# Will this change to a Trainium2 kernel pass its check?

The kernel runs 3 model parts in a row (nomic, lumina, bloom560) on the 8 cores of one Trainium2 chip. It is written with Tile and Bass and kept as a source tree under src/, which a build step joins into one file. The check builds it, runs it in the instruction-level simulator with the race detector on, and compares the outputs with a reference. The source before the change passes.

## The change

~~~diff
--- a/src/nomic/ffn.py
+++ b/src/nomic/ffn.py
@@ -33,31 +33,29 @@
         out.append((ps, core.pe.by(core.last_matmul)))
     return out
 def sibling(core, exchange, ready):
-    t = core.t
+    t, marks = core.t, []
     core.stream.need(core.nc.tensor, "n_wd")
     ready.wait(core.nc.tensor)
-    marks = []
     for j, (ps, done) in enumerate(_down(core, SIB, MAIN, 0, True)):
         marks.append(copy_out(core, j, t["n_part_main"][:, HALF * j:HALF * (j + 1)], ps, done))
         core.banks.slot[j].give(marks[-1])
-    main = exchange.post("n_rs_main", lambda r: [(r ^ 1, t["n_rs_main"][:, :], t["n_part_main"][:, :])], marks)
-    marks = []
-    core.n_rests = _down(core, RESTS, 2 * REST, 2, True)
+    return exchange.post("n_rs_main", lambda r: [(r ^ 1, t["n_rs_main"][:, :], t["n_part_main"][:, :])], marks)
+def rests(core):
+    t, marks = core.t, []
+    core.n_rests = _down(core, RESTS, 2 * REST, 0, True)
     for j, (ps, done) in enumerate(core.n_rests):
         marks.append(copy_out(core, j, t["n_part_rest"][REST:2 * REST, HALF * j:HALF * (j + 1)], ps[REST:2 * REST, :], done))
-    rest = exchange.post("n_rs_rest", lambda r: [(r ^ 1, t["n_rs_rest"][:, :], t["n_part_rest"][REST:2 * REST, :])], marks)
-    return main, rest
-def own(core, main_came, rest_came):
-    t, pe, c = core.t, core.nc.tensor, core.c
-    mains = _down(core, OWN, MAIN, 0, False)
-    out = []
-    for rows, halves, came, name in ((MAIN, mains, main_came, "main"), (REST, core.n_rests, rest_came, "rest")):
-        came.wait(pe)
-        for j, (ps, _) in enumerate(halves):
-            cols = slice(HALF * j, HALF * (j + 1))
-            ident = c["ident"][0:rows, 0:rows]
-            pairs = [(ident, t[f"n_x1_{name}"][0:rows, cols]), (ident, t[f"n_rs_{name}"][0:rows, cols])]
-            accumulate(core, ps[0:rows, :], pairs, start=False, skip_group_check=name == "rest")
-        out.append(([ps[0:rows, :] for ps, _ in halves], core.pe.by(core.last_matmul)))
-    return out
+    return marks
+def share_rests(core, exchange, marks):
+    t = core.t
+    return exchange.post("n_rs_rest", lambda r: [(r ^ 1, t["n_rs_rest"][:, :], t["n_part_rest"][REST:2 * REST, :])], marks)
+def own(core, name, came):
+    t, pe, rows = core.t, core.nc.tensor, MAIN if name == "main" else REST
+    halves = _down(core, OWN, MAIN, 2, False) if name == "main" else core.n_rests
+    came.wait(pe)
+    for j, (ps, _) in enumerate(halves):
+        cols, ident = slice(HALF * j, HALF * (j + 1)), core.c["ident"][0:rows, 0:rows]
+        pairs = [(ident, t[f"n_x1_{name}"][0:rows, cols]), (ident, t[f"n_rs_{name}"][0:rows, cols])]
+        accumulate(core, ps[0:rows, :], pairs, start=False, skip_group_check=name == "rest")
+    return [ps[0:rows, :] for ps, _ in halves], core.pe.by(core.last_matmul)
 
--- a/src/nomic/finish.py
+++ b/src/nomic/finish.py
@@ -11,7 +11,7 @@
         cols = slice(HALF * j, HALF * (j + 1))
         mark = core.dve.by(v.scalar_tensor_tensor(mid[0:rows, cols], halves[j], mo.mean(rows), t["n_rows"][0:rows, 2, cols],
                                                   core.alu.subtract, core.alu.mult))
-        core.banks.slot[2 * n + j].give(mark)
+        core.banks.slot[2 - 2 * n + j].give(mark)
     mark.wait(v)
     inv.wait(v)
     return core.dve.by(v.scalar_tensor_tensor(y[0:rows, :], mid[0:rows, :], mo.inv(rows), t["n_rows"][0:rows, 3, :],
--- a/src/nomic/flow.py
+++ b/src/nomic/flow.py
@@ -106,19 +106,21 @@
     fold = l_fold.Fold(core, mod_came)
     hid = n_ffn.hidden(core, marks, came, fold.between)
     b_cache.load_keys(core, [core.pe.mark()])
-    main_came, rest_came = n_ffn.sibling(core, exchange, hid)
+    main_came = n_ffn.sibling(core, exchange, hid)
     core.pin_table()
     x1.wait(pe)
-    main, rest = n_ffn.own(core, main_came, rest_came)
-    fed = core.pe.mark()
-    y_main = n_fin.normalize(core, 0, MAIN, "main", *main)
+    y_main = n_fin.normalize(core, 0, MAIN, "main", *n_ffn.own(core, "main", main_came))
     l_fold.gate_rows(core, 0)
     xn = l_hand.normalize(core, y_main)
+    rests = n_ffn.rests(core)
+    own = l_hand.turn(core, (core.banks.slot[4], core.banks.slot[6]), xn)
+    near, far = l_hand.share(core, exchange, own)
+    rest_came = n_ffn.share_rests(core, exchange, rests)
     l_fold.biases(core, False)
-    own = l_hand.turn(core, (core.banks.slot[4], core.banks.slot[0]), xn)
-    near, far = l_hand.share(core, exchange, own)
     l_fold.biases(core, True)
     l_fold.gate_rows(core, 1)
+    rest = n_ffn.own(core, "rest", rest_came)
+    fed = core.pe.mark()
     y_rest = n_fin.normalize(core, 1, REST, "rest", *rest)
     lefts = [main_came.left, rest_came.left, *(m.left for m in arrived)]
     core.l_padded = l_att.surround(core, exchange, [*core.now(), *lefts])
--- a/src/nomic/plan.py
+++ b/src/nomic/plan.py
@@ -50,10 +50,10 @@
     f.take("n_xhat_rest", [REST, D], BF16)
     h = Region(core, F2, P, (N_FFN, N_FFN))
     h.take("n_silu", [128, 2, UNIT], BF16)
-    m = Region(core, h.at, P, (N_FIN, N_FIN))
-    m.take("n_mid_main", [128, D], F32)
-    m.take("n_mid_rest", [REST, D], F32)
-    h.take("n_hidT", [128, FT, UNIT], BF16)
+    h.take("n_hidT", [128, FT, UNIT], BF16, (N_FFN, N_FIN))
     h.take("n_part_main", [128, D], BF16, (N_FFN, N_FIN))
     h.take("n_part_rest", [2 * REST, D], BF16, (N_FFN, N_FIN))
+    h.life = (N_FIN, N_FIN)
+    h.take("n_mid_main", [128, D], F32)
+    h.take("n_mid_rest", [REST, D], F32)
 
~~~

## Review

The change reorders the feed-forward reduction in src/nomic/ffn.py, moves bank slots in src/nomic/finish.py and moves tiles in src/nomic/plan.py. What do the lines of src/nomic/ffn.py before the change show about the bank slots that _down takes?

~~~text
$ cat -n src/nomic/ffn.py | sed -n '1,64p'
1	from src.common.glu import copy_out, first_tiles, tile
2	from src.common.mm import accumulate
3	from src.common.sems import Ring, Slot
4	from src.nomic.config import BLOCK, D, FT, KD, MAIN, REST, UNIT
5	HALF = D // 2
6	FIRST = 4
7	OWN, SIB, RESTS = slice(0, MAIN), slice(MAIN, 2 * MAIN), slice(2 * MAIN, UNIT)
8	def _tile(core, m):
9	    t, dests = core.t, []
10	    for first, n, at in ((0, MAIN, 0), (MAIN, REST, 2 * MAIN)):
11	        cols = t["n_hidT"][:, m, at:at + 2 * n].rearrange("p (i j) -> p i j", j=n)
12	        dests.append((cols, lambda view, a=first, n=n: view.rearrange("p (i j) -> p i j", j=BLOCK)[:, :, a:a + n]))
13	    cols = slice(128 * m, 128 * (m + 1))
14	    return [*([t[name][:, k, cols] for k in range(KD)] for name in ("n_wg", "n_wu")), dests]
15	def hidden(core, ready, came, between):
16	    t, pe = core.t, core.nc.tensor
17	    core.stream.need(pe, "n_wg", "n_wu")
18	    core.glu_banks = core.banks.ring(4, 5, 6, 7)
19	    silu = Ring(Slot(t["n_silu"][:, i, :]) for i in range(2))
20	    parts = [(marks, [t["n_x1T"][:, s, k, :] for k in range(KD)], BLOCK, range(FIRST)) for s, marks in enumerate((ready, (came,)))]
21	    mark = first_tiles(core, core.banks.ring(4, 5, 6, 7, 0, 1, 2, 3), [_tile(core, m) for m in range(FIRST)], parts, silu)
22	    rhs = [t["n_x1T"][:, :, k, :] for k in range(KD)]
23	    for m in range(FIRST, FT):
24	        mark = tile(core, *_tile(core, m)[:2], rhs, UNIT, silu, _tile(core, m)[2])
25	        between(m)
26	    return mark
27	def _down(core, which, rows, first, close):
28	    t, pe, out = core.t, core.nc.tensor, []
29	    for j in range(2):
30	        cols = slice(HALF * j, HALF * (j + 1))
31	        ps = core.banks.slot[first + j].take(pe)[0:rows, 0:HALF]
32	        accumulate(core, ps, [(t["n_hidT"][:, k, which], t["n_wd"][:, k, cols]) for k in range(FT)], stop=close)
33	        out.append((ps, core.pe.by(core.last_matmul)))
34	    return out
35	def sibling(core, exchange, ready):
36	    t = core.t
37	    core.stream.need(core.nc.tensor, "n_wd")
38	    ready.wait(core.nc.tensor)
39	    marks = []
40	    for j, (ps, done) in enumerate(_down(core, SIB, MAIN, 0, True)):
41	        marks.append(copy_out(core, j, t["n_part_main"][:, HALF * j:HALF * (j + 1)], ps, done))
42	        core.banks.slot[j].give(marks[-1])
43	    main = exchange.post("n_rs_main", lambda r: [(r ^ 1, t["n_rs_main"][:, :], t["n_part_main"][:, :])], marks)
44	    marks = []
45	    core.n_rests = _down(core, RESTS, 2 * REST, 2, True)
46	    for j, (ps, done) in enumerate(core.n_rests):
47	        marks.append(copy_out(core, j, t["n_part_rest"][REST:2 * REST, HALF * j:HALF * (j + 1)], ps[REST:2 * REST, :], done))
48	    rest = exchange.post("n_rs_rest", lambda r: [(r ^ 1, t["n_rs_rest"][:, :], t["n_part_rest"][REST:2 * REST, :])], marks)
49	    return main, rest
50	def own(core, main_came, rest_came):
51	    t, pe, c = core.t, core.nc.tensor, core.c
52	    mains = _down(core, OWN, MAIN, 0, False)
53	    out = []
54	    for rows, halves, came, name in ((MAIN, mains, main_came, "main"), (REST, core.n_rests, rest_came, "rest")):
55	        came.wait(pe)
56	        for j, (ps, _) in enumerate(halves):
57	            cols = slice(HALF * j, HALF * (j + 1))
58	            ident = c["ident"][0:rows, 0:rows]
59	            pairs = [(ident, t[f"n_x1_{name}"][0:rows, cols]), (ident, t[f"n_rs_{name}"][0:rows, cols])]
60	            accumulate(core, ps[0:rows, :], pairs, start=False, skip_group_check=name == "rest")
61	        out.append(([ps[0:rows, :] for ps, _ in halves], core.pe.by(core.last_matmul)))
62	    return out
~~~

Lines 27 to 61 of src/nomic/ffn.py show _down taking slots first+j, with sibling on 0 and 1 and rests on 2 and 3, and own reusing 0 and 1 for main. What order do the calls of src/nomic/flow.py have, and who uses fed and lefts?

~~~text
$ cat -n src/nomic/flow.py | sed -n '76,155p'
76	    turned = rope.flush()
77	    for kt in tiles:
78	        n_qkv.value(core, vring, kt)
79	        next(maxima)()
80	    turned.wait(pe)
81	    came.left.wait(v)
82	    att.spread_pair("n_pair")
83	    att.take((0, 2), (4, 5, 6), 7)
84	    free = [*core.now(), came.left]
85	    n_in.up(core, free)
86	    l_in.modulation(core)
87	    small(core)
88	    att.open()
89	    core.act.mark().wait(pe)
90	    att.run()
91	    arrived = n_att.send(core, exchange, att.scaled)
92	    core.stream.quiet(arrived[-1])
93	    n_in.down(core, free)
94	    tiles = n_out.begin(core, arrived)
95	    core.params.turn(core.banks.slot[4])
96	    core.params.ready.wait(act)
97	    scond = l_mod.condition(core)
98	    core.pin_table()
99	    l_prep.turn(core, core.banks.ring(5, 6), core.dve.mark())
100	    tiles = n_out.project(core, tiles, arrived)
101	    l_mod.matvec(core, range(5), scond)
102	    marks = n_out.normalize(core, tiles)
103	    came = n_out.send(core, exchange, marks)
104	    mod_came = l_mod.share(core, exchange, l_mod.matvec(core, range(5, 9), scond))
105	    x1 = n_out.natural(core)
106	    fold = l_fold.Fold(core, mod_came)
107	    hid = n_ffn.hidden(core, marks, came, fold.between)
108	    b_cache.load_keys(core, [core.pe.mark()])
109	    main_came, rest_came = n_ffn.sibling(core, exchange, hid)
110	    core.pin_table()
111	    x1.wait(pe)
112	    main, rest = n_ffn.own(core, main_came, rest_came)
113	    fed = core.pe.mark()
114	    y_main = n_fin.normalize(core, 0, MAIN, "main", *main)
115	    l_fold.gate_rows(core, 0)
116	    xn = l_hand.normalize(core, y_main)
117	    l_fold.biases(core, False)
118	    own = l_hand.turn(core, (core.banks.slot[4], core.banks.slot[0]), xn)
119	    near, far = l_hand.share(core, exchange, own)
120	    l_fold.biases(core, True)
121	    l_fold.gate_rows(core, 1)
122	    y_rest = n_fin.normalize(core, 1, REST, "rest", *rest)
123	    lefts = [main_came.left, rest_came.left, *(m.left for m in arrived)]
124	    core.l_padded = l_att.surround(core, exchange, [*core.now(), *lefts])
125	    y_came = n_fin.gather(core, exchange, [y_main, y_rest, *far])
126	    core.l_units = l_ffn.Units(core)
127	    banks = core.banks.ring(0, 1, 2, 3)
128	    core.kt_ready = [b_cache.turn(core, banks, two) for two in range(8)][-2:]
129	    core.stream.hold(*far)
130	    core.l_units.load(7, [fed, *lefts])
131	    l_in.out_projection(core, core.kt_ready)
132	    core.l_units.load(2, [*core.kt_ready, *lefts])
133	    return own, near, far, y_came
~~~

What do the lines of src/nomic/plan.py show about the region that holds n_hidT, n_part_main, n_part_rest and the mid tiles, and about the lives of the tiles?

~~~text
$ cat -n src/nomic/plan.py | sed -n '1,75p'
1	from src.common.arena import Region
2	from src.common.core import BF16, F32
3	from src.common.layout import A, F1, F2, P, P_FOLDED, P_MOD, W, WO
4	from src.common.norms import Moments
5	from src.common.stages import L_OUT, N_ATT, N_FFN, N_FIN, N_OUT, N_PREP, N_QKV
6	from src.nomic.config import BLOCK, D, FT, HEADS, KD, OWN, REST, T, UNIT
7	def place(core):
8	    w = Region(core, W, A, (N_PREP, N_FFN))
9	    w.take("n_wqkv", [128, 3, KD, 64 * HEADS], BF16, (N_PREP, N_QKV))
10	    w.take("n_wo", [128, KD, D], BF16, (N_PREP, N_OUT))
11	    w.take("n_wg", [128, KD, FT * 128], BF16)
12	    Region(core, P_FOLDED, P_MOD, (N_PREP, N_QKV)).take("n_wB", [128, KD, 128], BF16)
13	    s = Region(core, w.at, A, (N_QKV, N_ATT))
14	    s.take("n_KA", [128, T], BF16)
15	    s.take("n_QA", [128, OWN], BF16)
16	    core.t["n_att_at"] = s
17	    u = Region(core, WO, F2, (N_ATT, N_FFN))
18	    u.take("n_wu", [128, KD, FT * 128], BF16)
19	    u.take("n_wd", [128, FT, D], BF16)
20	    a = Region(core, A, F1, (N_PREP, N_FIN))
21	    a.take("n_rows", [128, 4, D], BF16)
22	    a.take("n_x_main", [128, D], BF16, (N_PREP, N_OUT))
23	    a.take("n_x_rest", [REST, D], BF16, (N_PREP, N_OUT))
24	    core.t["n_mo"] = [Moments(a, f"n_mo{i}", 2) for i in range(2)]
25	    a.take("n_mixT", [128, KD, BLOCK], BF16, (N_ATT, N_OUT))
26	    a.take("n_mixA", [128, OWN], BF16, (N_ATT, N_OUT))
27	    a.take("n_mixB", [64, OWN], BF16, (N_ATT, N_OUT))
28	    a.take("n_x1_main", [128, D], BF16, (N_OUT, N_FIN))
29	    a.take("n_x1_rest", [REST, D], BF16, (N_OUT, N_FIN))
30	    a.take("n_x1T", [128, 2, KD, BLOCK], BF16, (N_OUT, N_FFN))
31	    a.take("n_rs_main", [128, D], BF16, (N_FFN, N_FIN))
32	    a.take("n_rs_rest", [REST, D], BF16, (N_FFN, N_FIN))
33	    e = Region(core, F1, F2 + 1024, (N_PREP, N_QKV))
34	    e.take("n_xT", [128, 2, KD, OWN], BF16)
35	    e.take("n_tabT", [128, 2, T], BF16)
36	    core.t["n_rope_at"] = Region(core, e.at, e.at + 4608, (N_QKV, N_QKV))
37	    e.take("n_x_nat", [128, 10, D + 256], BF16, (N_PREP, N_PREP))
38	    e.at += 1024 + 2560
39	    e.take("n_cs", [128, 2, 10, 32], BF16, (N_PREP, N_PREP))
40	    k = Region(core, F2 + 1024, P, (N_PREP, N_ATT))
41	    k.take("n_KT", [128, HEADS, T], BF16)
42	    k.take("n_QT", [128, HEADS, OWN], BF16)
43	    k.take("n_V", [128, T // 128, HEADS, 128], BF16)
44	    core.t["n_sums_at"] = Region(core, k.at, P, (N_QKV, N_ATT))
45	    f = Region(core, F1, WO, (N_FIN, L_OUT))
46	    f.take("n_y_main", [128, D], BF16)
47	    f.take("n_y_rest", [REST, D], BF16)
48	    f.life = (N_OUT, N_OUT)
49	    f.take("n_xhat_main", [128, D], BF16)
50	    f.take("n_xhat_rest", [REST, D], BF16)
51	    h = Region(core, F2, P, (N_FFN, N_FFN))
52	    h.take("n_silu", [128, 2, UNIT], BF16)
53	    m = Region(core, h.at, P, (N_FIN, N_FIN))
54	    m.take("n_mid_main", [128, D], F32)
55	    m.take("n_mid_rest", [REST, D], F32)
56	    h.take("n_hidT", [128, FT, UNIT], BF16)
57	    h.take("n_part_main", [128, D], BF16, (N_FFN, N_FIN))
58	    h.take("n_part_rest", [2 * REST, D], BF16, (N_FFN, N_FIN))
~~~

Lines 51 to 58 of src/nomic/plan.py put the mid tiles over n_hidT before the change, and after it n_hidT lives to N_FIN and the mid tiles follow n_part_rest. n_wd at line 19 still ends at N_FFN. Open hazards: overlap above the new mid offsets, n_wd overwritten early, slots 0 to 3 and 4 and 6 blocking. Where are the other Regions placed?

~~~text
$ grep -rnE 'Region\(|^(A|F1|F2|P|W|WO|P_[A-Z]+|[A-Z0-9_, ]+) = |N_FIN|N_FFN|L_PREP' src
src/bloom/config.py:1:B, D, FF, E, PAST = 16, 1024, 4096, 64, 512
src/bloom/config.py:2:KD = D // 128
src/bloom/config.py:3:FT = FF // 8 // 128
src/bloom/config.py:4:EPS = 1e-05
src/bloom/config.py:5:VECTORS = ("g_a", "b_a", "g_m", "b_m", "b_o")
src/bloom/config.py:6:SCALE = 0.125
src/bloom/config.py:7:ABH = ("core_a", "core_b", "hbm")
src/bloom/config.py:8:SHARDS = {
src/bloom/plan.py:4:from src.common.stages import B_ATT, B_FFN, END, L_ATT, L_FFN, L_OUT, L_QKV, N_FIN, N_PREP
src/bloom/plan.py:7:    Region(core, KEYS, F1, (L_QKV, B_ATT)).take("b_KT", [128, B, PAST], BF16)
src/bloom/plan.py:8:    Region(core, P, P + 16384, (L_ATT, B_ATT)).take("b_V", [128, B, 2, 256], BF16)
src/bloom/plan.py:9:    Region(core, WO, WO + 18432, (N_FIN, N_FIN)).take("b_K", [128, B, 2, 256], BF16)
src/bloom/plan.py:10:    Region(core, P_WORK, P_WORK + 6144, (L_FFN, END)).take("b_wqkv", [128, 3, KD, 128], BF16)
src/bloom/plan.py:11:    a = Region(core, P_WORK + 9216, S, (L_FFN, END))
src/bloom/plan.py:16:    Region(core, F1, WO, (L_FFN, END)).take("b_wd", [128, FT, D], BF16)
src/bloom/plan.py:17:    c = Region(core, F2 + 6144 + 3072 + 6528, P, (L_FFN, END))
src/bloom/plan.py:48:    e = Region(core, F2 + 6144, F2 + 15744, (B_FFN, END))
src/bloom/attention.py:6:TOP, SUM, INV, NEW, SLOPE = range(5)
src/schedule.py:32:    region = Region(core, LOW, W, (N_PREP, END))
src/common/stages.py:1:(N_PREP, N_QKV, N_ATT, N_OUT, N_FFN, N_FIN, L_QKV, L_ATT, L_OUT, L_FFN, L_FIN, B_ATT, B_FFN, END) = range(14)
src/common/arena.py:4:BASE, TOP = LOW, 229368
src/common/core.py:6:F32, BF16 = mybir.dt.float32, mybir.dt.bfloat16
src/common/banks.py:3:F32, BF16 = mybir.dt.float32, mybir.dt.bfloat16
src/common/banks.py:4:BANK = 512
src/common/consts.py:6:E = 64
src/common/consts.py:7:STAGING = WO + 33664
src/common/consts.py:43:    staged = _load(core, Region(core, STAGING, STAGING + 2560, (N_PREP, N_PREP)), "const", narrow, core.stream)
src/common/layout.py:1:LOW, W, A, F1, WO, F2, P, S, END = 16512, 26624, 70400, 101248, 109568, 146432, 169728, 226304, 229368
src/common/layout.py:2:P_FOLDED = P + 13824
src/common/layout.py:3:P_MOD = P_FOLDED + 6912
src/common/layout.py:4:P_WORK = P_MOD + 12288
src/common/layout.py:5:P_TABLES = P_MOD + 27648
src/common/layout.py:6:FFN_STATE = WO
src/common/layout.py:7:KEYS = F1 - 16384
src/common/attention.py:7:SCALE = 0.125
src/common/attention.py:8:MAXROW = slice(64, 65)
src/common/attention.py:9:EARLY = 3
src/common/attention.py:10:SPARE = 4
src/common/attention.py:11:SOON = (1, 3, 5)
src/common/attention.py:12:LAG, RESUME = 2, 5
(128 lines in all)
~~~

src/common/layout.py lines 1 to 7 give F2 = 146432 and P = 169728. The Region of b_K, WO to WO+18432, has N_FIN. Lines 106 to 122 of src/nomic/flow.py call l_fold for the gates and biases. Which files make up src?

~~~text
$ wc -l src/*
     1 src/NAME
    97 src/bloom/attention.py
    40 src/bloom/cache.py
    14 src/bloom/config.py
    25 src/bloom/flow.py
    41 src/bloom/norm.py
    67 src/bloom/out.py
    49 src/bloom/plan.py
    28 src/bloom/qkv.py
   206 src/build.py
    25 src/common/arena.py
   208 src/common/attention.py
    24 src/common/banks.py
    51 src/common/consts.py
    44 src/common/core.py
    88 src/common/exchange.py
    67 src/common/glu.py
     3 src/common/heads.py
     7 src/common/layout.py
    14 src/common/mm.py
    38 src/common/norms.py
    39 src/common/params.py
    93 src/common/rope.py
    36 src/common/sems.py
     1 src/common/stages.py
    26 src/common/stream.py
    20 src/common/topology.py
    24 src/lumina/attention.py
    16 src/lumina/config.py
   102 src/lumina/ffn.py
    25 src/lumina/finish.py
    97 src/lumina/flow.py
    68 src/lumina/fold.py
    28 src/lumina/handover.py
    28 src/lumina/inputs.py
    27 src/lumina/mod.py
    86 src/lumina/out_proj.py
    76 src/lumina/plan.py
    23 src/lumina/prep.py
    28 src/lumina/qkv.py
     8 src/main.py
    27 src/nomic/attention.py
    16 src/nomic/config.py
    62 src/nomic/ffn.py
    25 src/nomic/finish.py
   133 src/nomic/flow.py
    45 src/nomic/inputs.py
    69 src/nomic/out_proj.py
    58 src/nomic/plan.py
    41 src/nomic/prep.py
    31 src/nomic/qkv.py
    50 src/schedule.py
  2545 total
~~~

The listing shows src/lumina/fold.py. Which banks do gate_rows and biases take and give?

~~~text
$ cat -n src/lumina/fold.py | sed -n '1,68p'
1	from src.common.heads import PAIR, SINGLE
2	from src.common.mm import accumulate
3	from src.common.sems import Ring, Slot
4	from src.lumina import mod
5	from src.lumina.config import KD, KX
6	PARTS = ((slice(0, 2), PAIR, 0), (slice(0, 2), SINGLE, 256), (slice(2, 3), slice(0, 192), 384))
7	class Fold:
8	    FIRST = 4
9	    def __init__(self, core, came):
10	        self.core, self.came = core, came
11	        self.ring = Ring(Slot(core.t["l_fold"][:, i, :, :]) for i in range(2))
12	    def between(self, m):
13	        core = self.core
14	        if m == self.FIRST:
15	            core.mod_ready = mod.vectors(core, self.came)
16	            for eng in (core.nc.scalar, core.nc.vector):
17	                core.stream.need(eng, "l_wraw")
18	        if 0 < m - self.FIRST <= KX:
19	            self._weights(m - self.FIRST - 1)
20	    def _weights(self, k):
21	        core, t, v = self.core, self.core.t, self.core.nc.vector
22	        raw, plus = t["l_wraw"], t["l_plus"]
23	        tmp = self.ring.next()
24	        tmp.take(core.nc.scalar)
25	        mark = core.on_act(tmp.view, raw[:, :, KX + k, :], "Copy", (core.mod_ready,), scale=plus[:, 0, KX + k:KX + k + 1])
26	        mark.wait(v)
27	        for n, heads, at in PARTS:
28	            low, high = raw[:, n, k, heads], tmp.view[:, n, heads]
29	            out = t["l_wf"][:, k, at:at + (heads.stop - heads.start) * (n.stop - n.start)].rearrange("p (n c) -> p n c", n=n.stop - n.start)
30	            mark = core.dve.by(v.scalar_tensor_tensor(out, low, plus[:, 0, k:k + 1], high, core.alu.mult, core.alu.add))
31	        tmp.give(mark)
32	def biases(core, single):
33	    t, pe = core.t, core.nc.tensor
34	    raw, mod0 = t["l_wraw"], t["l_modb"]
35	    if not single:
36	        core.stream.need(pe, "l_wraw")
37	        core.mod_ready.wait(pe)
38	        core.banks.slot[6].take(pe)
39	    ps = core.banks.slot[6].view
40	    for n in range(2):
41	        rows, col, heads = (slice(64 * n, 64 * (n + 1)), 2, SINGLE) if single else (slice(0, 128), n, PAIR)
42	        accumulate(core, ps[rows, col:col + 1], [(raw[:, n, k, heads], mod0[:, k:k + 1]) for k in range(KD)])
43	    if single:
44	        _kept(core, ps)
45	    else:
46	        accumulate(core, ps[0:1, 64:256], [(mod0[:, k:k + 1], raw[:, 2, k, :]) for k in range(KD)])
47	def _kept(core, ps):
48	    t, v = core.t, core.nc.vector
49	    core.pe.by(core.last_matmul).wait(v)
50	    gains = [core.params.col(f"l_gain{m}") for m in range(3)]
51	    mark = core.dve.by(v.tensor_copy(t["l_bias"][:, 0, :], ps[:, 0:3]))
52	    core.dve.by(v.tensor_copy(t["l_vbias"][:, :], ps[0:1, 64:256]))
53	    mark.wait(v)
54	    for m in range(3):
55	        last = core.dve.by(v.tensor_mul(t["l_bias"][:, 1, m:m + 1], t["l_bias"][:, 0, m:m + 1], gains[m]))
56	    core.banks.slot[6].give(last)
57	    last.wait(core.nc.scalar)
58	def gate_rows(core, n):
59	    t, pe = core.t, core.nc.tensor
60	    j, out = ((2, t["l_m2"]), (5, t["l_m5"]))[n]
61	    for q in range(3):
62	        bank = core.banks.slot[(5, 7)[q % 2]]
63	        ps = bank.take(pe)
64	        for i in range(4):
65	            col = KD * j + 4 * q + i
66	            lhsT = t["l_modb"][:, col:col + 1].to_broadcast([128, 128])
67	            inst = core.nc.tensor.matmul(ps[:, 128 * i:128 * (i + 1)], lhsT=lhsT, rhs=core.c["ident"], start=True, stop=True)
68	        bank.give(core.on_act(out[:, 512 * q:512 * (q + 1)], ps, "Copy", (core.pe.by(inst),)))
~~~

The listing shows src/lumina/handover.py. Which banks does turn use and give back, and what does share wait for there?

~~~text
$ cat -n src/lumina/handover.py | sed -n '1,28p'
1	from src.common.banks import half_words
2	from src.common.glu import copy_out
3	from src.common.mm import transposes
4	from src.common.norms import halved, scaled, scales, stats
5	from src.lumina.config import BLOCK, EPS, KX
6	def normalize(core, y_ready):
7	    t, v = core.t, core.nc.vector
8	    mo, y = t["l_mo"][0], halved(t["n_y_main"][:, :], 2)
9	    moved = scales(core, mo, 128, EPS, stats(core, mo, 128, y, [y_ready]))
10	    return [scaled(core, mo, 128, out, in_, moved, j == 0) for j, (out, in_) in enumerate(zip(halved(t["l_xn"][:, :], 2), y))]
11	def turn(core, banks, ready):
12	    t, pe, v = core.t, core.nc.tensor, core.nc.vector
13	    marks = []
14	    for j, (bank, mark) in enumerate(zip(banks, ready)):
15	        ks = slice(KX // 2 * j, KX // 2 * (j + 1))
16	        ps = half_words(bank.take(pe))[:, 0:KX // 2 * BLOCK].rearrange("p (k c) -> p k c", c=BLOCK)
17	        mark.wait(pe)
18	        done = core.pe.by(transposes(core, [(ps[:, k - ks.start, :], t["l_xn"][:, 128 * k:128 * (k + 1)]) for k in range(ks.start, ks.stop)]))
19	        marks.append(copy_out(core, j == 0, t["l_xnT"][:, 0, ks, :], ps, done))
20	        bank.give(marks[-1])
21	    return marks
22	def share(core, exchange, ready):
23	    x = core.t["l_xnT"]
24	    def moves(slots):
25	        return lambda r: [(r ^ s, x[:, s, :, :], x[:, 0, :, :]) for s in slots]
26	    near = exchange.post("l_xnT_pair", moves((1,)), ready), exchange.post("l_xnT_near", moves((2, 3)), ready)
27	    far = exchange.post("l_xnT_far", moves((4, 5)), [near[1].left]), exchange.post("l_xnT_last", moves((6, 7)))
28	    return near, far
~~~

Which tiles does src/lumina/plan.py place, at which offsets and in which stages, above F2 and over n_wd?

~~~text
$ cat -n src/lumina/plan.py | sed -n '1,76p'
1	from src.common.arena import Region
2	from src.common.core import BF16, F32
3	from src.common.layout import END, F1, F2, FFN_STATE, KEYS, P, P_FOLDED, P_MOD, P_TABLES, P_WORK, S, W, WO
4	from src.common.norms import Moments
5	from src.common.stages import L_ATT, L_FFN, L_FIN, L_OUT, L_QKV, N_ATT, N_FFN, N_FIN, N_OUT, N_PREP, N_QKV
6	from src.lumina.config import BLOCK, D, EARLY, FT, HEADS, KD, KX, MODS, NEXT, PAIR, T
7	def place(core, low):
8	    w = Region(core, W, W + 9 * 6144, (L_QKV, L_FFN))
9	    for i in range(9):
10	        w.take(f"l_kept{i}" if i < 2 else f"l_unit{i - 2}", [128, 3072], BF16)
11	    w = Region(core, FFN_STATE + 18432, F2, (L_FFN, L_FFN))
12	    for i in range(7, 10):
13	        w.take(f"l_unit{i}", [128, 3072], BF16)
14	    Region(core, WO, F2, (L_QKV, L_OUT)).take("l_wo", [128, KD, D], BF16)
15	    Region(core, P, P_FOLDED, (N_PREP, N_FFN)).take("l_wraw", [128, 3, KD, 64 * HEADS], BF16)
16	    Region(core, P_FOLDED, P_MOD, (N_FFN, L_QKV)).take("l_wf", [128, KX, 3 * 64 * HEADS], BF16)
17	    Region(core, P_MOD, P_TABLES, (N_PREP, N_OUT)).take("l_wmod", [128, KD, MODS * 128], BF16)
18	    low.take("l_cs", [128, 2, T // 128, 32], BF16)
19	    e = Region(core, P_TABLES, S, (N_PREP, N_ATT))
20	    e.take("l_nat", [128, T // 128, 256], BF16)
21	    Region(core, P_TABLES, S, (N_FFN, L_ATT)).take("l_m2", [128, D], BF16)
22	    e.life = (N_QKV, L_QKV)
23	    e.take("l_tabT", [128, 2, T], BF16)
24	    low.take("l_m5", [128, D], BF16)
25	    Region(core, P_WORK, S, (N_FFN, N_FFN)).take("l_fold", [128, 2, 3, 64 * HEADS], F32)
26	    Region(core, P_WORK, S, (N_FIN, N_FIN)).take("l_xn", [128, D // 2], BF16)
27	    Region(core, P_MOD, P_WORK, (N_FIN, L_QKV)).take("l_xnT", [128, 8, KX, BLOCK], BF16)
28	    core.t["l_rope_at"] = Region(core, P_WORK, P_TABLES, (L_QKV, L_QKV))
29	    core.t["l_att_at"] = Region(core, P_WORK, P_WORK + 12800, (L_ATT, L_ATT))
30	    o = Region(core, P_WORK, P_WORK + 10400, (L_OUT, L_OUT))
31	    o.take("l_xn2", [128, D], BF16)
32	    o.at += 3072
33	    Region(core, o.at, S, (L_FIN, L_FIN)).take("l_gated_y", [128, 512], F32)
34	    o.take("l_h2T_own", [128, KD, BLOCK], BF16, (L_OUT, L_FFN))
35	    e = Region(core, P + 16384, P_WORK, (L_OUT, L_FIN))
36	    e.take("l_h2b", [128, KD, NEXT], BF16)
37	    e.take("l_x2b", [128, 8, NEXT], F32)
38	    e.take("l_bparts", [128, 1024], BF16)
39	    e.take("b_oparts", [128, 1024], BF16)
40	    e.take("l_x2b_own", [128, 8, NEXT], F32)
41	    e.take("l_h2b_own", [128, KD, NEXT], BF16)
42	    e.life = (L_FFN, L_FIN)
43	    e.take("l_hidb", [128, EARLY, NEXT], BF16)
44	    e.take("l_silu", [128, 2, PAIR + NEXT], BF16)
45	    core.t["spare"] = e
46	    s = Region(core, S, END, (N_PREP, L_FIN))
47	    s.take("l_scond", [128, KD], BF16)
48	    s.take("l_modc", [128, MODS], F32)
49	    s.take("l_modT", [128, 8, MODS], F32)
50	    s.take("l_plus", [128, 2, KD], F32)
51	    s.take("l_modb", [128, 8 * MODS], BF16)
52	    s.take("l_bias", [128, 2, 3], F32)
53	    s.take("l_vbias", [1, 64 * HEADS], BF16)
54	    s.take("l_ones", [1, 128], BF16)
55	    core.t["l_mo"] = [Moments(s, f"l_mo{i}", 4) for i in range(2)]
56	    core.t["small"] = s
57	    a = Region(core, F2, P, (L_QKV, L_ATT))
58	    a.take("l_KT", [128, HEADS, T], BF16)
59	    a.take("l_QT", [128, HEADS, T], BF16)
60	    a.take("l_V", [128, T // 128, HEADS, 128], BF16)
61	    a.life = (L_ATT, L_OUT)
62	    a.take("l_mixA", [128, T], BF16)
63	    a.take("l_mixB", [64, T], BF16)
64	    Region(core, F1 + 3072, WO, (L_QKV, L_OUT)).take("l_mixT", [128, KD, BLOCK], BF16)
65	    Region(core, F1 + 6144, WO, (L_QKV, L_ATT)).take("l_QA", [128, T], BF16)
66	    Region(core, W + 9 * 6144, KEYS, (L_QKV, L_ATT)).take("l_KA", [128, T], BF16)
67	    b = Region(core, F2, P, (L_OUT, L_FIN))
68	    b.take("l_x2", [128, D], F32)
69	    b.life = (L_OUT, L_FFN)
70	    b.take("l_h2T", [128, KD, BLOCK], BF16)
71	    b.take("l_H", [128, KD, PAIR + NEXT], BF16)
72	    g = Region(core, FFN_STATE, FFN_STATE + 18432, (L_FFN, L_FIN))
73	    g.take("l_rs", [128, D], BF16)
74	    g.take("l_y", [128, D], BF16)
75	    g.take("l_hidT", [128, FT, PAIR], BF16)
76	    g.take("l_part", [128, D], BF16)
~~~

The change moves the post of n_rs_rest behind the share of the handover. How do post, left and wait work in src/common/exchange.py, and which semaphores do they use?

~~~text
$ cat -n src/common/exchange.py | sed -n '1,80p'
1	from concourse import bass
2	from src.common.sems import Mark
3	from src.common.topology import RANKS, address, die, engine_masks, rank_of
4	ROWS = 4
5	def _ones(masks):
6	    return sum(bin(m).count("1") for m in masks)
7	def _start(ap):
8	    return ap.start_partition() if str(ap.space).endswith("SB") or "SBUF" in str(ap.space) else 0
9	def _pieces(dst, src, engine, engines):
10	    at = (_start(dst) or _start(src)) // ROWS
11	    runs = sorted(range(engine, src.shape[0] // ROWS, engines), key=lambda j: ((at + j) >> 4, (at + j) & 7))
12	    first = len(runs) * engine // 16 % len(runs)
13	    return [([src[ROWS * j:ROWS * (j + 1)]], dst[ROWS * j:ROWS * (j + 1)]) for j in runs[first:] + runs[:first]]
14	class Post:
15	    def __init__(self, count, left, moves, after, only):
16	        self.count, self.left, self.after, self.only = count, left, after, only
17	        self.moves = [moves(r) for r in range(RANKS)]
18	        self._spread(16)
19	        if not self._even():
20	            self._spread(min(_ones([m]) for masks in self.masks for m in masks))
21	            assert self._even(), (self.came, self.own)
22	        count.n += max(self.came)
23	        left.n += max(self.own)
24	        self.mark = Mark(count, count.n)
25	        self.mark.left = Mark(left, left.n)
26	    def _spread(self, most):
27	        self.masks = [engine_masks(r, [(m[0], m[2].shape[0] // ROWS) for m in self.moves[r]], most, self.only) for r in range(RANKS)]
28	        self.own = [_ones(masks) for masks in self.masks]
29	        self.came = [0] * RANKS
30	        for moves, masks in zip(self.moves, self.masks):
31	            for (to, _, _), mask in zip(moves, masks):
32	                self.came[to] += _ones([mask])
33	    def _even(self):
34	        return len(set(self.came) - {0}) == 1 and len(set(self.own) - {0}) == 1
35	    def emit(self, pool, arm):
36	        r = rank_of(arm)
37	        for m in self.after:
38	            pool.wait_ge(m.count.sem, m.n)
39	        batch = []
40	        for (to, dst, src), mask in sorted(zip(self.moves[r], self.masks[r]), key=lambda m: die(m[0][0]) == die(r)):
41	            pa = address(arm, to)
42	            to_core = dict(rid=pa.rid, pnc=pa.pnc, write_sem=self.count.sem)
43	            if len(self.moves[r]) > 1:
44	                batch.append(bass.RemoteDMATransfer(dma_engine_mask=mask, srcs=[src], dsts=[bass.Dst(dst, **to_core)]))
45	                continue
46	            engines = [e for e in range(16) if mask >> e & 1]
47	            for i, e in enumerate(engines):
48	                pieces = [(s, [bass.Dst(d, **to_core)]) for s, d in _pieces(dst, src, i, len(engines))]
49	                batch.append(bass.RemoteDMATransfer(dma_engine_mask=1 << e, pieces=pieces))
50	        if batch:
51	            pool.remote_dma_fused(batch, local_sem=self.left.sem)
52	        else:
53	            pool.sem_inc(self.left.sem, max(self.own))
54	        if not self.came[r]:
55	            pool.sem_inc(self.count.sem, max(self.came))
56	class Chore:
57	    def __init__(self, count, build, after):
58	        self.count, self.build, self.after = count, build, after
59	        count.n += 1
60	        self.mark = Mark(count, count.n)
61	    def emit(self, pool, arm):
62	        for m in self.after:
63	            pool.wait_ge(m.count.sem, m.n)
64	        self.build(pool).then_inc(self.count.sem, 1)
65	class Exchange:
66	    def __init__(self, core):
67	        self.core, self.items = core, []
68	    def post(self, name, moves, after=(), only=None, left=None):
69	        p = Post(self.core.count(name), self.core.count((left or name) + "_left"), moves, list(after), only)
70	        self.items.append(p)
71	        p.mark.own = p.after
72	        return p.mark
73	    def chore(self, build, after=()):
74	        c = Chore(self.core.pool, build, list(after))
75	        self.items.append(c)
76	        return c.mark
77	    def emit(self):
78	        pool = self.core.nc.gpsimd
79	        counts = {id(p.left): p.left for p in self.items if isinstance(p, Post)}
80	        for arm in pool.switch_core_id(n=256):
~~~

src/lumina/fold.py lines 35 to 56 hold slot 6 from biases(False) to _kept, gate_rows uses 5 and 7, handover.turn gives its banks back, src/common/exchange.py waits the marks of after in post order. To be closed: mid tiles at the new offsets over older tiles. Which sizes does src/nomic/config.py give?

~~~text
$ cat -n src/nomic/config.py | sed -n '1,16p'
1	T, D, FF, E = 1280, 768, 3072, 64
2	KD = D // 128
3	HEADS = 3
4	MAIN, REST = 128, 32
5	BLOCK = MAIN + REST
6	OWN = 4 * BLOCK
7	UNIT = 2 * BLOCK
8	FT = FF // 2 // 128
9	EPS = 1e-05
10	def block_of(rank):
11	    return 4 * (rank % 2) + rank // 2
12	AB, ABH = ("core_a", "core_b"), ("core_a", "core_b", "hbm")
13	SHARDS = {
14	    "nomic_w_q": (None, AB), "nomic_w_k": (None, AB), "nomic_w_v": (None, AB),
15	    "nomic_w_gate": (None, "hbm"), "nomic_w_up": (None, "hbm"), "nomic_w_down": ("hbm", None),
16	}
~~~

src/nomic/config.py gives UNIT 320 and FT 12, so n_hidT takes 12*320*2 = 7680 bytes. src/lumina/plan.py lines 57 to 60 put l_KT, l_QT and l_V over F2, where hidT, parts and mid tiles lie. The next stage starts in src/lumina/flow.py. Which waits stand ahead of its first writes to l_KT, l_QT and l_V, and which of own, near and far does it use?

~~~text
$ cat -n src/lumina/flow.py | sed -n '1,60p'
1	from functools import partial
2	from src.bloom import attention as b_att
3	from src.bloom import cache as b_cache
4	from src.bloom import flow as bloom
5	from src.bloom import out as b_out
6	from src.common.rope import Rope
7	from src.lumina import attention as l_att
8	from src.lumina import ffn as l_ffn
9	from src.lumina import finish as l_fin
10	from src.lumina import out_proj as l_out
11	from src.lumina import qkv as l_qkv
12	from src.lumina.config import EARLY, FT, KD, UNIT
13	def layer(core, exchange, own, near, far, y_came):
14	    pe, v = core.nc.tensor, core.nc.vector
15	    rope = Rope(core, core.t["l_rope_at"], UNIT, "pairs", core.banks.ring(0, 4, 5), core.banks.ring(2), core.banks.ring(1))
16	    vring, tiles = core.banks.ring(3, 6, 7), iter(range(8))
17	    att = l_att.bound(core)
18	    maxima = iter(att.plan((1, 0), [partial(l_out.gate, core, k) for k in range(KD)]))
19	    jobs = [[l_qkv.job(core, kind, chunk) for kind in ("single", "keys", "queries")] for chunk in range(2)]
20	    def begin(chunk, first, *marks):
21	        for ms in (first, marks):
22	            for m in ms:
23	                m.wait(pe)
24	            l_qkv.value(core, vring, next(tiles))
25	        rope.flush()
26	        for job in jobs[chunk]:
27	            rope.open(job)
28	    begin(0, own, near[0])
29	    near[1].wait(pe)
30	    for job in jobs[0][:2]:
31	        rope.run(job)
32	        l_qkv.value(core, vring, next(tiles))
33	    rope.run(jobs[0][2])
34	    begin(1, [far[0]])
35	    far[1].wait(pe)
36	    for i, job in enumerate(jobs[1]):
37	        rope.run(job)
38	        if i == 1:
39	            single = core.dve.mark()
40	        if i == 2:
41	            att.lend(6, 4)
42	            vring = core.banks.ring(3)
43	            single.wait(pe)
44	            core.l_padded.wait(pe)
45	            next(maxima)()
46	        elif i == 0:
47	            l_qkv.value(core, vring, next(tiles))
48	    turned = rope.flush()
49	    next(maxima)()
50	    l_qkv.value(core, vring, next(tiles))
51	    for f in maxima:
52	        f()
53	        core.warm(core.banks.slot[1], 2)
54	    turned.wait(pe)
55	    for m in far:
56	        m.wait(v)
57	    att.spread_pair("l_pair")
58	    att.take((0, 2), (4, 5, 6), 7)
59	    b_cache.values(core, core.now())
60	    att.open()
~~~

src/lumina/flow.py lines 28 to 33 begin chunk 0 after own and near[0] and run its rope jobs after near[1] too, with no left mark; l_QT at F2+6144 overlies n_part_rest, still read by the n_rs_rest post. The pair's l_xnT_pair formerly followed its rest_came.wait, now not. src/nomic/flow.py lines 123 to 132 show lefts waited by surround and the unit loads. Into which tile and columns do the jobs of chunk 0 in src/lumina/qkv.py write?

~~~text
$ cat -n src/lumina/qkv.py | sed -n '1,28p'
1	from src.common.glu import copy_out
2	from src.common.mm import accumulate
3	from src.common.rope import Job, Norm
4	from src.lumina.config import BLOCK, EPS, HEADS, KX, UNIT
5	def _job(core, tile, chunk, dests):
6	    t = core.t
7	    span = slice(UNIT * chunk, UNIT * (chunk + 1))
8	    parts = []
9	    for half in range(2):
10	        slots = slice(4 * chunk + 2 * half, 4 * chunk + 2 * half + 2)
11	        pairs = [(t["l_wf"][:, k, 128 * tile:128 * (tile + 1)], t["l_xnT"][:, slots, k, :]) for k in range(KX)]
12	        parts.append((lambda view, at=UNIT // 2 * half: view[:, at:at + UNIT // 2].rearrange("p (a b) -> p a b", b=BLOCK), pairs))
13	    norm = Norm(t["l_bias"][:, 0, tile:tile + 1], core.params.col(f"l_gain{tile}"), t["l_bias"][:, 1, tile:tile + 1], EPS)
14	    tab = t["l_tabT"]
15	    return Job(parts, tab[:, 0, span], tab[:, 1, span], [(rows, d[:, span]) for rows, d in dests], norm)
16	def job(core, kind, chunk):
17	    t = core.t
18	    kinds = {"keys": (1, [(slice(0, 128), t["l_KA"])]), "queries": (0, [(slice(0, 128), t["l_QA"])]),
19	             "single": (2, [(slice(0, 64), t["l_QT"][0:64, 2, :]), (slice(64, 128), t["l_KT"][0:64, 2, :])])}
20	    tile, dests = kinds[kind]
21	    return _job(core, tile, chunk, dests)
22	def value(core, ring, b):
23	    t, pe = core.t, core.nc.tensor
24	    bank = ring.next()
25	    ps = bank.take(pe)[:, 0:64 * HEADS]
26	    accumulate(core, ps, [(t["l_xnT"][:, b, k, :], t["l_wf"][:, k, 384:576]) for k in range(KX)], stop=False)
27	    done = core.pe.by(accumulate(core, ps, [(t["l_ones"][:, :], t["l_vbias"][:, :])], start=False))
28	    bank.give(copy_out(core, b % 2 or b > 3, t["l_V"][:, b, :, 0:64], ps.rearrange("p (h e) -> p h e", e=64), done))
~~~

src/lumina/qkv.py lines 19 to 21 send the single job's query rows of chunk 0 to l_QT[0:64, 2, span], and flow lines 28 to 33 show no left mark ahead. Rope, Units and topology went unread, so a hidden wait stays possible. Does the check report the n_rs_rest source read against l_QT?

## Verdict

1. The change computes rests after main's finish, swaps the bank pairs, posts n_rs_rest after the l_xnT posts, and keeps n_hidT to N_FIN with the mid tiles behind the parts.
2. Space closes: 1280+7680+1536+1536+3072+3072 = 18176 bytes, below P-F2 = 23296. b_K takes 16*2*256*2 = 16384 bytes of its Region of 18432 bytes from WO, and n_wu takes 18432 (6*1536*2), so n_wd is clear; fed now follows rests.
3. Banks close: sibling gives 0 and 1, rests takes them, finish gives 2-2n+j. turn gives slot 6 before biases takes it.
4. Pool order closes: l_xnT_far waits for near[1].left, a count that src/common/exchange.py line 51 passes as local_sem, so no cycle appears.
5. The heaviest risk is n_part_rest, at F2+1280+7680+1536 = F2+10496. l_QT starts at likely F2+6144, so head 2 (F2+10240 on) covers it; the single job writes l_QT[0:64, 2, chunk 0], and the post reads partitions 32 to 63.
6. Before, the pair's turn followed its rest_came.wait, so near[0] proved that the post had been read. Now the pair sends l_xnT_pair before that wait. Chunk 0 waits for own, near[0] and near[1]; l_padded, which follows lefts, is awaited in chunk 1.
7. Rope and Units were not read, so a wait there is open. The read and the write are likely unordered: a data race.

Forecast: data race.

## The check

~~~text
tile_stack_nomic_lumina_bloom560.py: 50 modules, 2390 lines
E   concourse.bass_interp.WorkerRaceCondition: Worker process crashed during simulation: 1 (exit code 1), 3 (exit code 1), 4 (exit code 1), 5 (exit code 1), 7 (exit code 1)
E   Worker 1 raised bass_rust.RaceCondition: Single-core race (core 0)
E   WRITE(timed_kernel/l_QT_188) without proper synchronization with prior op READ(timed_kernel/n_part_rest_135) that updates n_rs_rest_left to 8, but this WRITE only waited on n_rs_rest_left >= 0. The prior op reads the source of core 0's remote-DMA group 12 and is complete once direction 0 of the group's 8 has arrived (directions are numbered from 0, transfer by transfer: first the read_sems of a transfer's sources on other cores, then the write_sems of its destinations; a group in which some transfer has neither has one more direction, which never arrives): it has not arrived. The prior op is SDMA packets on hostgen queue block 1 (after this core's REBASE #1) engines 0,1,2,3,8,9,10,11 (#8 on engine 0).
E   Prior Instruction I-5447 :  PL RemoteDMAHostgenTriggerAnt wait:S[act]>=148 out=[dt.bfloat16@timed_kernel/n_rs_rest_120_set:[[768, 4], [1, 768]], dt.bfloat16@timed_kernel/n_rs_rest_120_set+3072:[[768, 4], [1, 768]], dt.bfloat16@timed_kernel/n_rs_rest_120_set+6144:[[768, 4], [1, 768]], dt.bfloat16@timed_kernel/n_rs_rest_120_set+9216:[[768, 4], [1, 768]], dt.bfloat16@timed_kernel/n_rs_rest_120_set+12288:[[768, 4], [1, 768]], dt.bfloat16@timed_kernel/n_rs_rest_120_set+15360:[[768, 4], [1, 768]], dt.bfloat16@timed_kernel/n_rs_rest_120_set+18432:[[768, 4], [1, 768]], dt.bfloat16@timed_kernel/n_rs_rest_120_set+21504:[[768, 4], [1, 768]]] in=[dt.bfloat16@timed_kernel/n_part_rest_135_set+24576:[[768, 4], [1, 768]], dt.bfloat16@timed_kernel/n_part_rest_135_set+27648:[[768, 4], [1, 768]], dt.bfloat16@timed_kernel/n_part_rest_135_set+30720:[[768, 4], [1, 768]], dt.bfloat16@timed_kernel/n_part_rest_135_set+33792:[[768, 4], [1, 768]], dt.bfloat16@timed_kernel/n_part_rest_135_set+36864:[[768, 4], [1, 768]], dt.bfloat16@timed_kernel/n_part_rest_135_set+39936:[[768, 4], [1, 768]], dt.bfloat16@tim
E   Current Instruction I-2538 : DVE TensorTensor wait:S[act]>=165 out=[dt.bfloat16@timed_kernel/l_QT_188_set+2048:[[3072, 64], [1, 512]]] in=[dt.bfloat16@timed_kernel/rope_part0_2436_set:[[1024, 64], [1, 512]], dt.bfloat16@timed_kernel/rope_inv0_2441_set:[[512, 64], [1, 512]]] op=AluOpType.mult  update:S[dve]++1 layer=timed_kernel
E   Prior READ AP: PhysicalAccessPattern(ap=[[768, 4], [1, 768]], offset=24576, dtype=dt.bfloat16, dynamic_ap_info=None, memref='timed_kernel/n_part_rest_135', memsetref='timed_kernel/n_part_rest_135_set', shape_register=None, bass_ap=None)
E   Current WRITE AP: PhysicalAccessPattern(ap=[[3072, 64], [1, 512]], offset=2048, dtype=dt.bfloat16, dynamic_ap_info=None, memref='timed_kernel/l_QT_188', memsetref='timed_kernel/l_QT_188_set', shape_register=None, bass_ap=None)
E   Shadow view of prior READ:1498
E   Shadow view of current WRITE:1895
E   Prior Instruction Traceback:
E     File "test_sim_stack_nomic_lumina_bloom560.py", line 1161, in test_tile_stack_nomic_lumina_bloom560
E       _rtest()
E     File "test_sim_stack_nomic_lumina_bloom560.py", line 867, in test_tile_stack_nomic_lumina_bloom560
E       _ret = tile_stack_nomic_lumina_bloom560_kernel(tc, ins, outs)
E     File "src/main.py:8, in tile_stack_nomic_lumina_bloom560_kernel
E       schedule__run(tc, ins, outs)
E     File "src/schedule.py:43, in schedule__run
E       exchange.emit()
E     File "src/common/exchange.py:82, in emit
E       item.emit(pool, arm)
E     File "src/common/exchange.py:51, in emit
E       pool.remote_dma_fused(batch, local_sem=self.left.sem)
E     File "concourse/bass.py", line 778, in checked
E   Current Instruction Traceback:
E     File "test_sim_stack_nomic_lumina_bloom560.py", line 1161, in test_tile_stack_nomic_lumina_bloom560
E       _rtest()
E     File "test_sim_stack_nomic_lumina_bloom560.py", line 867, in test_tile_stack_nomic_lumina_bloom560
E       _ret = tile_stack_nomic_lumina_bloom560_kernel(tc, ins, outs)
E     File "src/main.py:8, in tile_stack_nomic_lumina_bloom560_kernel
E       schedule__run(tc, ins, outs)
E     File "src/schedule.py:42, in schedule__run
E       lumina_flow__layer(core, exchange, *nomic_flow__layer(core, exchange))
E     File "src/lumina/flow.py:31, in lumina_flow__layer
E       rope.run(job)
E     File "src/common/rope.py:23, in run
E       self._turn(*self.pending.pop(0))
E     File "src/common/rope.py:90, in _turn
E       mark = core.dve.by(last(dest, one[rows, :], two[rows, :]))
E   caused by RuntimeError: in instruction I-2538: OpDebugInfo(OpDebugInfoData { op_name: None, tensorizer_id: None, filename: Some("tile_stack_nomic_lumina_bloom560.py"), lineno: Some(658), bass_funcname: Some("common_rope__Rope._turn"), kernel_name: Some("test_tile_stack_nomic_lumina_bloom560:timed_kernel"), 
E   (The other workers' errors are in this exception's `raised`, and on stderr.)
1 failed
~~~

## Finding the cause

The check answered with a RaceCondition: the DVE write of l_QT from src/common/rope.py line 90 met the n_rs_rest source read, with n_rs_rest_left awaited at 0 instead of 8. Which engine makes each write to the destinations of a rope job there?

~~~text
$ cat -n src/common/rope.py | sed -n '14,93p'
14	        self.part = Ring(Slot(region.take(f"rope_part{i}", [128, 2, width], BF16)) for i in range(2))
15	        self.banks_in, self.banks_swap, self.banks_norm = banks_in, banks_swap, banks_norm
16	        if banks_norm:
17	            self.square = Ring(Slot(region.take(f"rope_sq{i}", [128, width], BF16)) for i in range(2))
18	            self.inv = Ring(Slot((region.take(f"rope_ln{i}", [128, width], F32), region.take(f"rope_inv{i}", [128, width], BF16))) for i in range(2))
19	        self.pending, self.opened = [], {}
20	    def run(self, job, lag=1):
21	        self.project(job)
22	        while len(self.pending) > lag:
23	            self._turn(*self.pending.pop(0))
24	    def flush(self):
25	        while self.pending:
26	            self._turn(*self.pending.pop(0))
27	        return self.core.dve.mark()
28	    def open(self, job):
29	        bank = self.banks_in.next()
30	        ps = bank.take(self.core.nc.tensor)[:, 0:self.width]
31	        self.opened[id(job)] = bank, ps
32	        take, pairs = job.parts[0]
33	        accumulate(self.core, take(ps), pairs)
34	    def project(self, job):
35	        core, n = self.core, self.width
36	        if id(job) not in self.opened:
37	            self.open(job)
38	        bank, ps = self.opened.pop(id(job))
39	        for take, pairs in job.parts[1:]:
40	            accumulate(core, take(ps), pairs)
41	        done = core.pe.by(core.last_matmul)
42	        raw = self.raw.next()
43	        raw.take(core.nc.scalar)
44	        if job.norm:
45	            copied = core.on_act(raw.view[:, :], ps, "Identity", (done,), scale=job.norm.gain, bias=job.norm.gained)
46	            sq = self.square.next()
47	            sq.take(core.nc.scalar)
48	            squared = core.on_act(sq.view[:, :], ps, "Square", bias=job.norm.bias)
49	            bank.give(squared)
50	        else:
51	            sq = squared = None
52	            copied = core.on_act(raw.view[:, :], ps, "Copy", (done,))
53	            bank.give(copied)
54	        self.pending.append((job, raw, copied, sq, squared))
55	    def _scale(self, job, sq, squared):
56	        core, n = self.core, self.width
57	        bank = self.banks_norm.next()
58	        ps = bank.take(core.nc.tensor)[:, 0:n]
59	        squared.wait(core.nc.tensor)
60	        summed = core.pe.by(accumulate(core, ps, [(core.c["heads"], sq.view[:, :])]))
61	        sq.give(summed)
62	        slot = self.inv.next()
63	        ln, inv = slot.take(core.nc.scalar)
64	        mark = core.on_act(ln[:, :], ps, "Ln", (summed,), scale=1.0 / 64, bias=core.c[f"eps{job.norm.eps}"])
65	        bank.give(mark)
66	        return slot, inv, core.on_act(inv[:, :], ln[:, :], "Exp", (mark,), scale=-0.5)
67	    def _turn(self, job, raw, copied, sq, squared):
68	        core, n, v = self.core, self.width, self.core.nc.vector
69	        bank = self.banks_swap.next()
70	        ps = bank.take(core.nc.tensor)[:, 0:n]
71	        copied.wait(core.nc.tensor)
72	        swapped = core.pe.by(accumulate(core, ps, [(self.swap, raw.view[:, :])]))
73	        if job.norm:
74	            slot, inv, inverted = self._scale(job, sq, squared)
75	        part = self.part.next()
76	        part.take(v)
77	        copied.wait(v)
78	        core.dve.by(v.tensor_mul(part.view[:, 0, :], raw.view[:, :], job.cos))
79	        swapped.wait(v)
80	        both = core.dve.by(v.tensor_mul(part.view[:, 1, :], ps, job.sin))
81	        bank.give(both)
82	        raw.give(both)
83	        both.wait(v)
84	        one, two, last = part.view[:, 0, :], part.view[:, 1, :], v.tensor_add
85	        if job.norm:
86	            core.dve.by(v.tensor_add(one, one, two)).wait(v)
87	            inverted.wait(v)
88	            two, last = inv, v.tensor_mul
89	        for rows, dest in job.dests:
90	            mark = core.dve.by(last(dest, one[rows, :], two[rows, :]))
91	        if job.norm:
92	            slot.give(mark)
93	        part.give(mark)
~~~

The printed message is worker 1's. Which tiles do the race messages in check.log name, and is each of them l_QT against n_part_rest?

~~~text
$ grep -rnE 'without proper synchronization|raised bass_rust|SemaphoreRace|uninitialized' check.log
350:E   Worker 1 raised bass_rust.RaceCondition: Single-core race (core 0)
351:E   WRITE(timed_kernel/l_QT_188) without proper synchronization with prior op READ(timed_kernel/n_part_rest_135) that updates n_rs_rest_left to 8, but this WRITE only waited on n_rs_rest_left >= 0. The prior op reads the source of core 0's remote-DMA group 12 and is complete once direction 0 of the group's 8 has ar
~~~

l_QT is written by rope jobs. Which lines of src name l_QT?

~~~text
$ grep -rnE 'l_QT|l_padded|rest_came' src
src/nomic/flow.py:118:    rest_came = n_ffn.share_rests(core, exchange, rests)
src/nomic/flow.py:122:    rest = n_ffn.own(core, "rest", rest_came)
src/nomic/flow.py:125:    lefts = [main_came.left, rest_came.left, *(m.left for m in arrived)]
src/nomic/flow.py:126:    core.l_padded = l_att.surround(core, exchange, [*core.now(), *lefts])
src/lumina/flow.py:44:            core.l_padded.wait(pe)
src/lumina/plan.py:59:    a.take("l_QT", [128, HEADS, T], BF16)
src/lumina/attention.py:5:    for view, value in constants(t["l_KT"], t["l_QT"], t["l_V"]):
src/lumina/attention.py:13:    att.bind(t["l_KT"], t["l_QT"], t["l_KA"], t["l_QA"], t["l_V"], dest)
src/lumina/qkv.py:19:             "single": (2, [(slice(0, 64), t["l_QT"][0:64, 2, :]), (slice(64, 128), t["l_KT"][0:64, 2, :])])}
~~~

A wait on n_rs_rest_left by DVE could stand ahead of src/lumina/flow.py line 31. How do the changed lines of src/nomic/flow.py stand now, from the sibling call to the return?

~~~text
$ cat -n src/nomic/flow.py | sed -n '104,135p'
104	    mod_came = l_mod.share(core, exchange, l_mod.matvec(core, range(5, 9), scond))
105	    x1 = n_out.natural(core)
106	    fold = l_fold.Fold(core, mod_came)
107	    hid = n_ffn.hidden(core, marks, came, fold.between)
108	    b_cache.load_keys(core, [core.pe.mark()])
109	    main_came = n_ffn.sibling(core, exchange, hid)
110	    core.pin_table()
111	    x1.wait(pe)
112	    y_main = n_fin.normalize(core, 0, MAIN, "main", *n_ffn.own(core, "main", main_came))
113	    l_fold.gate_rows(core, 0)
114	    xn = l_hand.normalize(core, y_main)
115	    rests = n_ffn.rests(core)
116	    own = l_hand.turn(core, (core.banks.slot[4], core.banks.slot[6]), xn)
117	    near, far = l_hand.share(core, exchange, own)
118	    rest_came = n_ffn.share_rests(core, exchange, rests)
119	    l_fold.biases(core, False)
120	    l_fold.biases(core, True)
121	    l_fold.gate_rows(core, 1)
122	    rest = n_ffn.own(core, "rest", rest_came)
123	    fed = core.pe.mark()
124	    y_rest = n_fin.normalize(core, 1, REST, "rest", *rest)
125	    lefts = [main_came.left, rest_came.left, *(m.left for m in arrived)]
126	    core.l_padded = l_att.surround(core, exchange, [*core.now(), *lefts])
127	    y_came = n_fin.gather(core, exchange, [y_main, y_rest, *far])
128	    core.l_units = l_ffn.Units(core)
129	    banks = core.banks.ring(0, 1, 2, 3)
130	    core.kt_ready = [b_cache.turn(core, banks, two) for two in range(8)][-2:]
131	    core.stream.hold(*far)
132	    core.l_units.load(7, [fed, *lefts])
133	    l_in.out_projection(core, core.kt_ready)
134	    core.l_units.load(2, [*core.kt_ready, *lefts])
135	    return own, near, far, y_came
~~~

src/common/rope.py lines 89 and 90 write each destination on DVE, and the one race message in check.log pairs l_QT with n_part_rest. The patch lets DVE wait for rest_came.left after the unit load at line 134 of src/nomic/flow.py. Does the check then pass with that wait alone?

The message names the DVE multiply from src/common/rope.py line 90 that writes l_QT head 2, chunk 0, against the read of n_part_rest by the n_rs_rest post, whose n_rs_rest_left mark of 8 this write had not awaited. Both tiles share bytes from F2+10496 on. Before the change, the pair ran rest_came.wait ahead of l_hand.turn, so near[0], awaited in src/lumina/flow.py line 28, came after the pair had received n_rs_rest. The change moved that wait to line 122 of src/nomic/flow.py, behind turn and share at lines 116 and 117, so near[0] proves nothing of the rest. The waits on lefts at lines 126 and 132 stand on the pool and on the stream, not ahead of the write on DVE.

~~~diff
--- a/src/nomic/flow.py
+++ b/src/nomic/flow.py
@@ -132,5 +132,6 @@
     core.l_units.load(7, [fed, *lefts])
     l_in.out_projection(core, core.kt_ready)
     core.l_units.load(2, [*core.kt_ready, *lefts])
+    rest_came.left.wait(core.nc.vector)
     return own, near, far, y_came
 
~~~

The kernel likely passes: DVE waits for n_rs_rest_left at 8 ahead of its first l_QT write, and the pool posts n_rs_rest without waiting for a later DVE instruction, so no cycle is likely. A second race with another tile of that region remains possible but unlikely.

~~~text
tile_stack_nomic_lumina_bloom560.py: 50 modules, 2391 lines
Relative error of output 0 in the simulator: 4.432e-03
Relative error of output 1 in the simulator: 5.046e-03
Relative error of output 2 in the simulator: 6.592e-03
1 passed
~~~

## Why

In the changed kernel the n_rs_rest post reads n_part_rest, and DVE, in src/common/rope.py line 90, writes l_QT head 2 over some of the same bytes. Before the change, the pair's PE met the wait on rest_came ahead of l_hand.turn, so l_xnT_pair, awaited as near[0] in src/lumina/flow.py, followed the arrival of n_rs_rest; the change put turn and share ahead of that wait. The check raised RaceCondition on these two tiles, with n_rs_rest_left awaited at 0 where 8 was due. With rest_came.left.wait(core.nc.vector) added before the return in src/nomic/flow.py, it passed; no run isolates the older chain. In these runs the l_QT write held when it followed either near[0] sent after the pair's wait on rest_came or DVE's own wait on rest_came.left, and failed when it followed neither.

Read before the verdict: src/nomic/ffn.py:1-64, src/nomic/flow.py:76-155, src/nomic/plan.py:1-75, src/lumina/fold.py:1-68, src/lumina/handover.py:1-28, src/lumina/plan.py:1-76, src/common/exchange.py:1-80, src/nomic/config.py:1-16, src/lumina/flow.py:1-60, src/lumina/qkv.py:1-28.
